# Will this change to a Trainium2 kernel pass its check?

The kernel runs 3 model parts in a row (pe, gru, lumina) on the 8 cores of one Trainium2 chip. It is written with Tile and Bass and kept as a source tree under src/, which a build step joins into one file. The check builds it, runs it in the instruction-level simulator with the race detector on, and compares the outputs with a reference. The source before the change passes.

## The change

~~~diff
--- a/src/gru/layer.py
+++ b/src/gru/layer.py
@@ -27,5 +27,5 @@
     steps.run(k, g, entry.spread, entry.last, between)
     tables.use(k, tables.ATTENTION)
     late = output.rows(k, g, 4, 2, 0, [(k.dve, g.mul_n[5])], sb.g_y1[:, 1])
-    return g, late, lambda: output.rows(k, g, 0, 4, 2, [(k.act, g.sig_z[5])], sb.g_y1[:, 0])
+    return g, late, lambda: output.rows(k, g, 0, 4, 3, [], sb.g_y1[:, 0])
 
--- a/src/gru/plan.py
+++ b/src/gru/plan.py
@@ -5,20 +5,20 @@
 ROWS = (
     ("g_w_in", W0, (P, 6, 2304), BF, "down", "gru"),
     ("g_w_back", W0 + 27648, (P, 6, 2304), BF, "down", "gru"),
-    ("g_w_o", W0 + 55296, (P, 6, 768), BF, "down", "gru_out"),
+    ("g_w_o", W0 + 55296, (P, 6, 768), BF, "down", "l_wo"),
     ("g_h", G0, (P, 2, 192), F32, "down", "gru"),
     ("g_hb", G0 + 1536, (P, 192), BF, "down", "gru"),
     ("g_hT", G0 + 1920, (P, 6, 7, 32), BF, "down", "gru_out"),
     ("g_xT", G0 + 4608, (P, 6, 6, 32), BF, "down", "gru_out"),
     ("g_b_in", G0 + 6912, (1, 2304), BF, "down", "gru"),
-    ("g_b_o", G0 + 11520, (1, 768), BF, "down", "gru_out"),
+    ("g_b_o", G0 + 11520, (1, 768), BF, "down", "l_wo"),
     ("g_r", A0 + 25856, (P, 192), F32, "gru", "gru"),
     ("g_z", A0 + 26624, (P, 192), F32, "gru", "gru"),
     ("g_xn", A0 + 34688, (P, 2, 192), F32, "gru", "gru"),
     ("g_u", A0 + 28160, (P, 192), F32, "gru", "gru"),
     ("g_t", A0 + 28928, (P, 192), F32, "gru", "gru"),
     ("g_n", A0 + 29696, (P, 192), F32, "gru", "gru"),
-    ("g_hC", A0 + 33536, (P, 6, 6, 16), BF, "gru", "gru_out"),
-    ("g_y1", A0 + 30464, (P, 2, 768), BF, "gru", "l_in"),
+    ("g_hC", A0 + 33536, (P, 6, 6, 16), BF, "gru", "l_wo"),
+    ("g_y1", A0 + 30464, (P, 2, 768), BF, "gru", "l_wo"),
 )
 
--- a/src/lumina/layer.py
+++ b/src/lumina/layer.py
@@ -14,8 +14,7 @@
         self.batch, self.mark = enter.load_angles(k), None
     def make(self, k):
         self.mark = enter.tables(k, self.batch)
-def heads(k, angles):
-    ones = enter.blank(k)
+def heads(k, angles, ones):
     warm(k, BANK_SPARE, 8)
     h = enter.spread(k, mod.gains(k))
     turns, v = project.run(k, h, angles, ones)
--- a/src/lumina/mlp.py
+++ b/src/lumina/mlp.py
@@ -23,7 +23,7 @@
         k.dve.after(k.act, silu[j])
         hid[j] = k.dve.mark(nc.vector.tensor_mul(sb.l_hid[:, j], sb.l_sg[:, j % 2], up))
     return hid
-def run(k, x2_mark, sent):
+def run(k, x2_mark):
     nc, sb = k.nc, k.sb
     hid = hidden(k)
     k.stream.wait(k.pe, "l_down")
@@ -35,7 +35,7 @@
         for j in range(HC):
             k.pe.after(k.dve, hid[j])
             inst = nc.tensor.matmul(ps, lhsT=sb.l_w_down[:, j, m * P : (m + 1) * P], rhs=sb.l_hid[:, j], start=(j == 0), stop=(j == HC - 1))
-        spreads.append(reduce.spread(k, m, ps, k.pe.mark(inst), sent))
+        spreads.append(reduce.spread(k, m, ps, k.pe.mark(inst)))
     reduce.exchange(k, "ff", spreads, "h2")
     ff, mark = reduce.total(k, "ff", BANK_SUM, [])
     gate = mod.vector(k, GATE_M, 0, KC).unsqueeze(2).broadcast_to([P, KC, OWN])
--- a/src/lumina/output.py
+++ b/src/lumina/output.py
@@ -18,7 +18,7 @@
             k.pe.after(*spreads[m - 4])
         nc.tensor.matmul(ps, lhsT=sb.l_w_o[:, 0, cols], rhs=sb.l_mix[:, 0], start=True, stop=False)
         mark = k.pe.mark(nc.tensor.matmul(ps, lhsT=sb.l_w_o[0:64, 1, cols], rhs=sb.l_mix[0:64, 1], start=False, stop=True))
-        spreads.append(reduce.spread(k, m, ps, mark, 0))
+        spreads.append(reduce.spread(k, m, ps, mark))
     reduce.exchange(k, "att", spreads, "nall")
 def finish(k, x_mark):
     nc, sb = k.nc, k.sb
--- a/src/lumina/plan.py
+++ b/src/lumina/plan.py
@@ -58,12 +58,10 @@
     ("l_y", V0 + 29696, (P, 12, 32), BF, "l_down", "end"),
     ("l_yn", V0 + 30464, (32, 1536), BF, "l_down", "end"),
 )
-HEADS_USE = (
-    "k_mats", "k_eps", "k_minus", "v_cols", "l_mod", "l_g1", "l_g2", "l_nall", "l_hT", "l_cosT", "l_sinT",
-    "l_sq", "l_rs", "l_ln", "l_qg", "l_t1", "l_t2", "l_qa", "l_ka", "l_va", "l_PT", "l_lnr", "l_rl", "l_m2", "l_mix", "l_send", "l_recv", "l_w_qkv",
-    "l_w_o", "l_w_gate", "l_w_up", "l_w_down",
+MIDDLE_USE = (
+    "k_mats", "k_eps", "pe_y0", "g_w_o", "g_hC", "g_b_o", "g_y1", "l_mod", "l_g2", "l_recv", "l_x2", "l_xT", "l_x2b", "l_c", "l_sq2", "l_rstd",
+    "l_h2", "l_h2all",
 )
-MIDDLE_USE = ("k_mats", "k_eps", "l_mod", "l_g2", "l_recv", "l_x2", "l_xT", "l_x2b", "l_c", "l_sq2", "l_rstd", "l_h2", "l_h2all")
 TAIL_USE = (
     "k_mats", "l_mod", "l_recv", "l_x2", "l_h2all", "l_w_gate", "l_w_up", "l_w_down", "l_sg", "l_hid", "l_send", "l_c2", "l_y", "l_yn",
 )
--- a/src/lumina/reduce.py
+++ b/src/lumina/reduce.py
@@ -1,14 +1,14 @@
 from src.lumina.config import KC, OWN
-def spread(k, m, ps, mark, free):
+def spread(k, m, ps, mark):
     dst, src = k.sb.l_send[:, :, m], ps.rearrange("p (s t) -> p s t", t=OWN)
     line, copy = ((k.act, k.nc.scalar.copy), (k.dve, k.nc.vector.tensor_copy))[m % 2]
     line.after(k.pe, mark)
-    k.x.departed(line, free)
+    k.x.departed(line, k.send_free)
     return line, line.mark(copy(dst, src))
 def exchange(k, key, spreads, behind):
     for line, mark in spreads[-2:]:
         k.pool.after(line, mark)
-    k.x.scatter(key, k.sb.l_recv[:, :, :], k.sb.l_send[:, :, :, :].rearrange("p s m t -> p s (m t)"), (k.pool, behind))
+    k.send_free = k.x.scatter(key, k.sb.l_recv[:, :, :], k.sb.l_send[:, :, :, :].rearrange("p s m t -> p s (m t)"), (k.pool, behind))
 def total(k, key, bank, free):
     ps = k.sb.bank(bank)[:, 0 : KC * OWN]
     k.x.arrived(k.pe, key)
--- a/src/main.py
+++ b/src/main.py
@@ -16,7 +16,7 @@
         self.pe, self.act, self.dve = Line(tc, nc.tensor, "pe"), Line(tc, nc.scalar, "act"), Line(tc, nc.vector, "dve")
         self.pool, self.sp = Line(tc, nc.gpsimd, "pool"), Line(tc, nc.sync, "sp")
         self.stream, self.x = Stream(tc, self.sp), Exchange(tc, nc)
-        self.up_done = {}
+        self.up_done, self.send_free = {}, 0
         self.sb = Arena(tc.nc, [*consts.ROWS, *vectors.ROWS, *pe_plan.ROWS, *gru_plan.ROWS, *lumina_plan.ROWS])
         consts.name_matrices(self.sb)
 def input_shard_spec():
--- a/src/pe/plan.py
+++ b/src/pe/plan.py
@@ -40,7 +40,7 @@
     ("pe_h2", A0 + 15360, (P, 8, 160), BF, "wo", "up"),
     ("pe_rstd", A0 + 17920, (P, 2, 160), F32, "wo", "wo"),
     ("pe_hid", A0 + 29184, (P, 32, 160), BF, "up", "down"),
-    ("pe_y0", A0 + 19200, (P, 8, 160), BF, "down", "gru_out"),
+    ("pe_y0", A0 + 19200, (P, 8, 160), BF, "down", "l_wo"),
     ("pe_y0n", A0 + 21760, (P, 2, 1024), BF, "down", "gru_out"),
 )
 
--- a/src/schedule.py
+++ b/src/schedule.py
@@ -18,26 +18,26 @@
         angles = lumina.Angles(k)
         g, late, early = gru.run(k, entry)
         x = enter.norm_and_send(k, g, late)
+        ones = enter.blank(k)
         wide, narrow = mlp.rows(k, y)
+        k.pe.after(k.dve, narrow)
+        angles.make(k)
         k.x.arrived(k.pool, "nall")
         y0.send(k, 0, 128, sb.pe_y0n[:, 0], (k.act, wide))
         y0.send(k, 128, 32, sb.pe_y0n[0:32, 1], (k.dve, narrow))
+        lumina.prefetch_late(k)
+        lumina.heads(k, angles.mark, ones)
+        y0.arrived(k, k.sp)
+    with passage(k, "middle", plan.MIDDLE_USE, (y1,)):
         y1.send(k, 64, 32, sb.g_y1[0:32, 1], (k.act, late))
         y1.send(k, 0, 64, sb.g_y1[0:64, 0], (k.act, early()))
-        angles.make(k)
-    with passage(k, "heads", plan.HEADS_USE, (y0, y1)):
-        lumina.prefetch_late(k)
-        lumina.heads(k, angles.mark)
+        x2 = lumina.middle(k, x)
         y1.arrived(k, k.sp)
-        y0.arrived(k, k.sp)
-    y1.store(k, k.outs[1], 6, 0)
-    with passage(k, "middle", plan.MIDDLE_USE):
-        x2 = lumina.middle(k, x)
-        sent = k.x.sent
         k.x.arrived(k.sp, "h2")
     y0.store(k, k.outs[0], 10, 0)
+    y1.store(k, k.outs[1], 6, 0)
     with passage(k, "tail", plan.TAIL_USE, (y2,)):
-        rows = mlp_of_lumina.run(k, x2, sent)
+        rows = mlp_of_lumina.run(k, x2)
         y2.send(k, 0, 32, sb.l_yn[:, :], *rows)
         k.x.departed(k.pool, k.x.sent)
         y2.arrived(k, k.sp)
~~~

## Review

Nothing has been printed beyond the change itself, which moves work between the passages of src/schedule.py and lengthens the lives of several tiles. What does src/schedule.py hold before the change, and in what order do its passages stand?

~~~text
$ cat -n src/schedule.py | sed -n '1,60p'
1	from concourse import mybir
2	from src.common.results import Rows
3	from src.common.sections import passage, trunk
4	from src.gru import layer as gru
5	from src.lumina import enter, plan
6	from src.lumina import layer as lumina
7	from src.lumina import mlp as mlp_of_lumina
8	from src.pe import layer as pe
9	from src.pe import mlp
10	def run(k):
11	    with k.tc.manual_schedule(engines={mybir.EngineType.SP}):
12	        stages(k)
13	def stages(k):
14	    sb = k.sb
15	    y0, y1, y2 = Rows(k, "y0", 160, 1024), Rows(k, "y1", 96, 768), Rows(k, "y2", 32, 1536)
16	    with trunk(k, "trunk"):
17	        y, entry = pe.run(k)
18	        angles = lumina.Angles(k)
19	        g, late, early = gru.run(k, entry)
20	        x = enter.norm_and_send(k, g, late)
21	        wide, narrow = mlp.rows(k, y)
22	        k.x.arrived(k.pool, "nall")
23	        y0.send(k, 0, 128, sb.pe_y0n[:, 0], (k.act, wide))
24	        y0.send(k, 128, 32, sb.pe_y0n[0:32, 1], (k.dve, narrow))
25	        y1.send(k, 64, 32, sb.g_y1[0:32, 1], (k.act, late))
26	        y1.send(k, 0, 64, sb.g_y1[0:64, 0], (k.act, early()))
27	        angles.make(k)
28	    with passage(k, "heads", plan.HEADS_USE, (y0, y1)):
29	        lumina.prefetch_late(k)
30	        lumina.heads(k, angles.mark)
31	        y1.arrived(k, k.sp)
32	        y0.arrived(k, k.sp)
33	    y1.store(k, k.outs[1], 6, 0)
34	    with passage(k, "middle", plan.MIDDLE_USE):
35	        x2 = lumina.middle(k, x)
36	        sent = k.x.sent
37	        k.x.arrived(k.sp, "h2")
38	    y0.store(k, k.outs[0], 10, 0)
39	    with passage(k, "tail", plan.TAIL_USE, (y2,)):
40	        rows = mlp_of_lumina.run(k, x2, sent)
41	        y2.send(k, 0, 32, sb.l_yn[:, :], *rows)
42	        k.x.departed(k.pool, k.x.sent)
43	        y2.arrived(k, k.sp)
44	    y2.store(k, k.outs[2], 2, 0)
~~~

src/schedule.py shows four sections: trunk, heads, middle and tail, with y0 and y1 passed to heads at line 28; the change folds heads into trunk and gives y1 to middle. What do passage and trunk in src/common/sections.py do at entry and exit?

~~~text
$ cat -n src/common/sections.py | sed -n '1,80p'
1	from contextlib import contextmanager
2	def trunk(k, name):
3	    return k.tc.tile_critical(name=name)
4	@contextmanager
5	def passage(k, name, uses, rows=()):
6	    fin = k.tc.alloc_semaphore(f"fin_{name}")
7	    lines = (k.pe, k.act, k.dve, k.pool, k.sp)
8	    done = {(fin, len(lines)): k.sb.whole(uses)}
9	    done |= {(r.got, 1): [r.buf[:, :, :]] for r in rows}
10	    with k.tc.tile_critical(name=name, done=done):
11	        yield
12	        for line in lines:
13	            line.after(line, line.n)
14	            line.e.nop().then_inc(fin, 1)
~~~

src/common/sections.py shows trunk is a tile_critical with no done map and passage one with done, fin counting 5 lines. Which rows of src/lumina/plan.py lie at which bytes and stages, so that the lengthened g_w_o can be set against them?

~~~text
$ cat -n src/lumina/plan.py | sed -n '1,75p'
1	from src.common.names import BF, F32, P
2	from src.pe.plan import A0
3	W0 = 68608
4	V0 = 4096
5	L0, L1 = A0, A0 + 29184 + 18048
6	ROWS = (
7	    ("l_w_qkv", W0, (P, 12, 576), BF, "down", "l_qkv"),
8	    ("l_w_o", W0 + 13824, (P, 2, 1536), BF, "down", "l_wo"),
9	    ("l_w_mod0", A0 + 29184, (P, 12, 640), BF, "wo", "wo"),
10	    ("l_w_mod3", A0 + 44544, (P, 12, 128), BF, "wo", "wo"),
11	    ("l_w_mod1", 4096, (P, 12, 256), BF, "att", "wo"),
12	    ("l_w_mod2", A0 + 20736, (P, 12, 128), BF, "wo", "wo"),
13	    ("l_w_gate", W0 + 47616, (P, 12, 512), BF, "gru", "l_ff"),
14	    ("l_w_up", W0 + 59904, (P, 12, 512), BF, "gru", "l_ff"),
15	    ("l_w_down", W0 + 72192, (P, 4, 1536), BF, "gru", "l_down"),
16	    ("l_silu", 3264, (P, 12), BF, "start", "wo"),
17	    ("l_modown", 3296, (P, 9), F32, "start", "gru"),
18	    ("l_mod", 3360, (P, 8, 9), F32, "start", "end"),
19	    ("l_g1", 3648, (P, 12), F32, "start", "end"),
20	    ("l_g2", 3712, (P, 12), F32, "start", "end"),
21	    ("l_th", 3776, (P, 12), F32, "start", "gru"),
22	    ("l_c0", 3872, (P, 12), F32, "start", "gru"),
23	    ("l_n", L0, (P, 768), BF, "l_in", "l_in"),
24	    ("l_nT", L0 + 1536, (P, 6, 32), BF, "l_in", "l_in"),
25	    ("l_nall", L0 + 7680, (P, 8, 6, 32), BF, "up", "l_in"),
26	    ("l_xT", L1, (P, 6, 32), BF, "l_in", "l_wo"),
27	    ("l_angx", W0 + 84480, (P, 8, 2, 32, 2), BF, "gru", "l_in"),
28	    ("l_angn", W0 + 86528, (P, 2, 2, 32), BF, "gru", "l_in"),
29	    ("l_cosT", W0 + 86784, (P, 256), BF, "gru", "l_qkv"),
30	    ("l_sinT", W0 + 87296, (P, 256), BF, "gru", "l_qkv"),
31	    ("l_recv", V0, (P, 8, 384), BF, "l_in", "l_down"),
32	    ("l_h2all", V0 + 6144, (P, 8, 12, 32), BF, "l_in", "l_ff"),
33	    ("l_hT", V0 + 12288, (P, 12, 256), BF, "l_in", "l_qkv"),
34	    ("l_sq", V0 + 18432, (P, 3, 256), BF, "l_qkv", "l_qkv"),
35	    ("l_rs", V0 + 19968, (P, 3, 256), F32, "l_qkv", "l_qkv"),
36	    ("l_ln", V0 + 23040, (P, 3, 256), F32, "l_qkv", "l_qkv"),
37	    ("l_qg", V0 + 26112, (P, 3, 256), BF, "l_qkv", "l_qkv"),
38	    ("l_t1", V0 + 27648, (P, 3, 256), BF, "l_qkv", "l_qkv"),
39	    ("l_t2", V0 + 29184, (P, 3, 256), BF, "l_qkv", "l_qkv"),
40	    ("l_qa", V0 + 30720, (P, 3, 256), BF, "l_in", "l_att"),
41	    ("l_ka", V0 + 32256, (P, 3, 256), BF, "l_in", "l_att"),
42	    ("l_va", V0 + 33792, (P, 2, 3, 128), BF, "l_in", "l_att"),
43	    ("l_PT", V0 + 35328, (P, 3, 2, 256), BF, "l_att", "l_att"),
44	    ("l_lnr", V0 + 38400, (P, 2, 256), F32, "l_att", "l_att"),
45	    ("l_rl", V0 + 40448, (P, 2, 256), F32, "l_att", "l_att"),
46	    ("l_m2", V0 + 42496, (P, 6), BF, "l_att", "l_att"),
47	    ("l_mix", V0 + 42528, (P, 2, 256), BF, "l_att", "l_wo"),
48	    ("l_send", V0 + 43552, (P, 8, 12, 32), BF, "l_wo", "l_down"),
49	    ("l_x2", V0 + 18432, (P, 12, 32), F32, "l_wo", "l_down"),
50	    ("l_x2b", V0 + 19968, (P, 12, 32), BF, "l_wo", "l_wo"),
51	    ("l_c", V0 + 20736, (P, 12, 32), F32, "l_wo", "l_wo"),
52	    ("l_sq2", V0 + 22272, (P, 12, 32), BF, "l_wo", "l_wo"),
53	    ("l_rstd", V0 + 23040, (P, 2, 32), F32, "l_wo", "l_wo"),
54	    ("l_h2", V0 + 23296, (P, 12, 32), BF, "l_wo", "l_wo"),
55	    ("l_hid", V0 + 24064, (P, 4, 256), BF, "l_ff", "l_down"),
56	    ("l_sg", V0 + 26112, (P, 2, 256), F32, "l_ff", "l_ff"),
57	    ("l_c2", V0 + 28160, (P, 12, 32), F32, "l_down", "l_down"),
58	    ("l_y", V0 + 29696, (P, 12, 32), BF, "l_down", "end"),
59	    ("l_yn", V0 + 30464, (32, 1536), BF, "l_down", "end"),
60	)
61	HEADS_USE = (
62	    "k_mats", "k_eps", "k_minus", "v_cols", "l_mod", "l_g1", "l_g2", "l_nall", "l_hT", "l_cosT", "l_sinT",
63	    "l_sq", "l_rs", "l_ln", "l_qg", "l_t1", "l_t2", "l_qa", "l_ka", "l_va", "l_PT", "l_lnr", "l_rl", "l_m2", "l_mix", "l_send", "l_recv", "l_w_qkv",
64	    "l_w_o", "l_w_gate", "l_w_up", "l_w_down",
65	)
66	MIDDLE_USE = ("k_mats", "k_eps", "l_mod", "l_g2", "l_recv", "l_x2", "l_xT", "l_x2b", "l_c", "l_sq2", "l_rstd", "l_h2", "l_h2all")
67	TAIL_USE = (
68	    "k_mats", "l_mod", "l_recv", "l_x2", "l_h2all", "l_w_gate", "l_w_up", "l_w_down", "l_sg", "l_hid", "l_send", "l_c2", "l_y", "l_yn",
69	)
~~~

src/lumina/plan.py gives W0 at 68608, and l_send at V0 + 43552 from l_wo on. Which W0 does src/gru/plan.py use, so that g_w_o can be placed in bytes?

~~~text
$ cat -n src/gru/plan.py | sed -n '1,30p'
1	from src.common.names import BF, F32, P
2	from src.pe.plan import A0
3	W0 = 4096
4	G0 = A0 + 29184 + 10240
5	ROWS = (
6	    ("g_w_in", W0, (P, 6, 2304), BF, "down", "gru"),
7	    ("g_w_back", W0 + 27648, (P, 6, 2304), BF, "down", "gru"),
8	    ("g_w_o", W0 + 55296, (P, 6, 768), BF, "down", "gru_out"),
9	    ("g_h", G0, (P, 2, 192), F32, "down", "gru"),
10	    ("g_hb", G0 + 1536, (P, 192), BF, "down", "gru"),
11	    ("g_hT", G0 + 1920, (P, 6, 7, 32), BF, "down", "gru_out"),
12	    ("g_xT", G0 + 4608, (P, 6, 6, 32), BF, "down", "gru_out"),
13	    ("g_b_in", G0 + 6912, (1, 2304), BF, "down", "gru"),
14	    ("g_b_o", G0 + 11520, (1, 768), BF, "down", "gru_out"),
15	    ("g_r", A0 + 25856, (P, 192), F32, "gru", "gru"),
16	    ("g_z", A0 + 26624, (P, 192), F32, "gru", "gru"),
17	    ("g_xn", A0 + 34688, (P, 2, 192), F32, "gru", "gru"),
18	    ("g_u", A0 + 28160, (P, 192), F32, "gru", "gru"),
19	    ("g_t", A0 + 28928, (P, 192), F32, "gru", "gru"),
20	    ("g_n", A0 + 29696, (P, 192), F32, "gru", "gru"),
21	    ("g_hC", A0 + 33536, (P, 6, 6, 16), BF, "gru", "gru_out"),
22	    ("g_y1", A0 + 30464, (P, 2, 768), BF, "gru", "l_in"),
23	)
~~~

The arithmetic on printed offsets closes the placement: g_w_o takes 4096 + 55296 to 68608, while l_send ends at 4096 + 43552 + 6144 = 53792 and l_w_qkv starts at 68608. The plan lines give l_qa, l_ka and l_va at V0 + 30720 and above, on bytes of g_w_back (4096 + 27648 on), and the change moves enter.blank ahead of the nall wait. What does src/lumina/enter.py write in blank, norm_and_send, spread and tables, on which engines and behind which waits?

~~~text
$ cat -n src/lumina/enter.py | sed -n '1,80p'
1	from src.common import consts, norm, rope
2	from src.common.lines import Batch
3	from src.common.names import ALU, P
4	from src.lumina import load, mod
5	from src.lumina.config import EPS, KC, SHIFT_A, XC
6	BANK_X, BANK_N, BANK_ANGLES = 5, 6, 7
7	def turn(k, rows, mark, bank, out, copier):
8	    ps = k.sb.bank_bf(bank)[:, 0 : XC * 32]
9	    k.pe.after(*mark)
10	    for c in range(XC):
11	        inst = k.nc.tensor.transpose(ps[:, c * 32 : (c + 1) * 32], rows[:, c * P : (c + 1) * P], k.sb.k_ident[0:32, 0:32])
12	    copier.after(k.pe, k.pe.mark(inst))
13	    copy = k.nc.scalar.copy if copier is k.act else k.nc.vector.tensor_copy
14	    return copier.mark(copy(out.rearrange("p c t -> p (c t)"), ps))
15	def norm_and_send(k, g, rows_mark):
16	    nc, sb = k.nc, k.sb
17	    y = sb.g_y1[0:32, 1]
18	    k.dve.after(k.act, rows_mark)
19	    for i in range(2):
20	        inst = nc.vector.bn_stats(sb.v_st[0:32, 0, i], y[:, 384 * i : 384 * i + 384])
21	    k.dve.chain(inst)
22	    stats = k.dve.mark(nc.vector.bn_aggr(sb.v_mv[0:32, 0], sb.v_st[0:32, 0].rearrange("p a b -> p (a b)")))
23	    rs = sb.v_rs[0:32, 0:1]
24	    k.pool.after(k.dve, stats)
25	    k.pool.chain(nc.gpsimd.tensor_scalar_add(rs, sb.v_mv[0:32, 0, 1:2], EPS))
26	    root = k.pool.mark(consts.inverse_root(k, rs, 1, 32))
27	    k.dve.after(k.pool, root)
28	    k.dve.after(k.dve, stats)
29	    n = k.dve.mark(nc.vector.tensor_scalar(out=sb.l_n[0:32, :], in0=y, scalar1=sb.v_mv[0:32, 0, 0:1], scalar2=rs, op0=ALU.subtract, op1=ALU.mult))
30	    k.pe.after(k.act, g.heads[6])
31	    k.pe.after(k.dve, g.tails[6])
32	    x = turn(k, y, (k.act, rows_mark), BANK_X, sb.l_xT[:, :, :], k.act)
33	    k.pool.after(k.dve, turn(k, sb.l_n[0:32, :], (k.dve, n), BANK_N, sb.l_nT[:, :, :], k.dve))
34	    k.x.gather("nall", sb.l_nall[:, :, :, :].rearrange("p r c t -> p r (c t)"), sb.l_nT[:, :, :].rearrange("p c t -> p (c t)"), (k.pool, "mod"))
35	    return x
36	def load_angles(k):
37	    batch = Batch(k.tc, "l_angles")
38	    k.pool.after(k.pe, k.down_done)
39	    load.angles(k, batch)
40	    return batch
41	def tables(k, batch):
42	    sb = k.sb
43	    batch.done(k.pool)
44	    angles = rope.Tables(sb.l_angx, BANK_ANGLES)
45	    angles.add(k, [(sb.l_angn[:, i], out[:, :].rearrange("p (c s b) -> p s c b", s=2, b=16)) for i, out in enumerate((sb.l_cosT, sb.l_sinT))])
46	    return angles.copied
47	def blank(k):
48	    nc, sb = k.nc, k.sb
49	    nc.vector.memset(sb.l_qa[64:128, :, :], 0.0)
50	    nc.vector.memset(sb.l_ka[64:128, :, :], 1.0)
51	    return k.dve.mark(nc.vector.memset(sb.l_va[:, :, :, :], 1.0))
52	def spread(k, gains):
53	    sb, marks = k.sb, []
54	    k.act.after(k.dve, gains)
55	    k.dve.after(k.dve, gains)
56	    for line in (k.dve, k.act):
57	        k.x.arrived(line, "nall")
58	    for c in range(KC):
59	        dst = sb.l_hT[:, c].rearrange("p (r t) -> p r t", t=32)
60	        line = (k.dve, k.act)[c % 2]
61	        marks.append((line, norm.affine(k, line, dst, sb.l_nall[:, :, c % XC], sb.l_g1[:, c : c + 1], mod.vector(k, SHIFT_A, c))))
62	    return marks
~~~

The diff drops enter.blank from heads in src/lumina/layer.py. In what order do heads, middle and prefetch_late stand in this file, and which helpers do they call?

~~~text
$ cat -n src/lumina/layer.py | sed -n '1,60p'
1	from src.common import tables
2	from src.common.warm import warm
3	from src.lumina import attention, enter, load, mlp, mod, output, project
4	BANK_SPARE = 7
5	def prefetch_early(k):
6	    for key, out, in_ in load.projection_weights(k):
7	        k.stream.push(key, out, in_, [(k.pe, k.up_done[7])])
8	def prefetch_late(k):
9	    k.x.arrived(k.sp, "nall")
10	    for key, out, in_ in load.mlp_weights(k):
11	        k.stream.push(key, out, in_, [(k.pe, k.down_done)])
12	class Angles:
13	    def __init__(self, k):
14	        self.batch, self.mark = enter.load_angles(k), None
15	    def make(self, k):
16	        self.mark = enter.tables(k, self.batch)
17	def heads(k, angles):
18	    ones = enter.blank(k)
19	    warm(k, BANK_SPARE, 8)
20	    h = enter.spread(k, mod.gains(k))
21	    turns, v = project.run(k, h, angles, ones)
22	    return output.partials(k, attention.run(k, turns, v))
23	def middle(k, x):
24	    x2 = output.finish(k, x)
25	    tables.use(k, tables.SILU)
26	    return x2
~~~

The src/lumina/enter.py lines answer the blank question: norm_and_send line 33 makes DVE copy behind PE transposes, so the later memsets follow the PE reads of g_w_back; line 44 uses bank 7, as warm does by BANK_SPARE. Which banks does src/lumina/project.py write in heads, and behind which waits?

~~~text
$ cat -n src/lumina/project.py | sed -n '1,75p'
1	from src.common import norm, rope, vectors
2	from src.common.names import ACT, ALU, P
3	from src.lumina.config import KC, TILES, TOKENS
4	BANKS_MEAN, BANKS_V = (3, 4, 5), (6, 7)
5	LOADS = (("l_qkv0",), ("l_qkv1",), ("l_qkv2", "l_qkv3"))
6	def packs(sb):
7	    low, high = slice(0, 64), slice(64, 128)
8	    return (
9	        ("lumina_gq", [(low, sb.l_qa[0:64, 0]), (high, sb.l_qa[0:64, 1])]),
10	        ("lumina_gk", [(low, sb.l_ka[0:64, 0]), (high, sb.l_ka[0:64, 1])]),
11	        ("lumina_gqk", [(low, sb.l_qa[0:64, 2]), (high, sb.l_ka[0:64, 2])]),
12	    )
13	def product(k, i, h):
14	    nc, sb = k.nc, k.sb
15	    ps = sb.bank(i)[:, 0:TOKENS]
16	    for key in LOADS[i]:
17	        k.stream.wait(k.pe, key)
18	    for c in range(KC):
19	        k.pe.after(*h[c])
20	        inst = nc.tensor.matmul(ps, lhsT=sb.l_w_qkv[:, c, i * P : (i + 1) * P], rhs=sb.l_hT[:, c], start=(c == 0), stop=(c == KC - 1))
21	    raw = k.pe.mark(inst)
22	    k.act.after(k.pe, raw)
23	    return raw, k.act.mark(nc.scalar.activation(out=sb.l_sq[:, i], in_=ps, func=ACT.Square))
24	def head_norm(k, i, raw, square, gain):
25	    nc, sb = k.nc, k.sb
26	    ms = sb.bank(BANKS_MEAN[i])[:, 0:TOKENS]
27	    k.pe.after(k.act, square)
28	    mean = k.pe.mark(nc.tensor.matmul(ms, lhsT=sb.k_head[:, :], rhs=sb.l_sq[:, i], start=True, stop=True))
29	    m = norm.root(k, BANKS_MEAN[i], TOKENS, mean, 1, sb.k_eps[:, 1:2], sb.l_ln[:, i], sb.l_rs[:, i])
30	    k.dve.after(k.pe, raw)
31	    k.dve.after(k.act, m)
32	    return k.dve.mark(nc.vector.scalar_tensor_tensor(out=sb.l_qg[:, i], in0=sb.bank(i)[:, 0:TOKENS], scalar=vectors.col(k, gain), in1=sb.l_rs[:, i], op0=ALU.mult, op1=ALU.mult))
33	def values(k, t, h):
34	    nc, sb = k.nc, k.sb
35	    ps = sb.bank(BANKS_V[t])[:, 0:192]
36	    k.stream.wait(k.pe, "l_qkv4")
37	    for c in range(KC):
38	        inst = nc.tensor.matmul(ps, lhsT=sb.l_hT[:, c, t * P : (t + 1) * P], rhs=sb.l_w_qkv[:, c, 384:576], start=(c == 0), stop=(c == KC - 1))
39	    k.act.after(k.pe, k.pe.mark(inst))
40	    for head in range(3):
41	        at = 64 * (head % 2)
42	        inst = nc.scalar.copy(sb.l_va[:, t, head, at : at + 64], ps[:, 64 * head : 64 * head + 64])
43	    return k.act.mark(inst)
44	def run(k, h, tables, ones):
45	    sb = k.sb
46	    raws, squares, turns = {}, {}, {}
47	    plan = packs(sb)
48	    k.pe.after(k.act, tables)
49	    raws[0], squares[0] = product(k, 0, h)
50	    raws[1], squares[1] = product(k, 1, h)
51	    normed = {0: head_norm(k, 0, raws[0], squares[0], plan[0][0])}
52	    raws[2], squares[2] = product(k, 2, h)
53	    normed[1] = head_norm(k, 1, raws[1], squares[1], plan[1][0])
54	    k.act.after(k.dve, ones)
55	    values(k, 0, h)
56	    normed[2] = head_norm(k, 2, raws[2], squares[2], plan[2][0])
57	    for i in range(3):
58	        if i == 1:
59	            v = values(k, 1, h)
60	        k.dve.after(k.act, tables)
61	        turns[i] = rope.rotate(k, sb.l_qg[:, i], (k.dve, normed[i]), TOKENS, sb.l_cosT[:, :], sb.l_sinT[:, :], i, (k.dve, normed[i]), sb.l_t1[:, i], sb.l_t2[:, i], plan[i][1])
62	    return turns, v
~~~

The trunk exit between trunk and heads goes away in the change, so PSUM hand-over in heads now rests on explicit waits. Which banks do the transposes of mlp.rows in src/pe/mlp.py use, and which engine copies wide and narrow out?

~~~text
$ cat -n src/pe/mlp.py | sed -n '25,85p'
25	    bias = sb.v_bdls[:, :].unsqueeze(2).broadcast_to([P, KC, OWN])
26	    k.dve.after(*ready[0])
27	    return act, k.dve.mark(nc.vector.tensor_tensor(out=sb.pe_x2[:, :, :], in0=sb.pe_x2[:, :, :], in1=bias, op=ALU.add))
28	def down(k, act, x2_mark, follow):
29	    nc, sb = k.nc, k.sb
30	    y = {}
31	    for m in range(KC):
32	        ps = sb.bank(BANKS[m % 4])[:, 0:OWN]
33	        k.pe.after(k.act, act[24 + m % 4])
34	        k.pe.after(k.dve, y.get(m - 4))
35	        for j in range(HC):
36	            if m == 0:
37	                k.pe.after(k.act, act[j])
38	                if j % 4 == 0:
39	                    k.stream.wait(k.pe, f"w_dn{j // 4}")
40	            w = sb.w_dn[:, j] if j < DN_HEAD else sb.w_dn_tail[:, j - DN_HEAD]
41	            inst = nc.tensor.matmul(ps, lhsT=w[:, m * P : (m + 1) * P], rhs=sb.pe_hid[:, j], start=(j == 0), stop=(j == HC - 1))
42	        k.dve.after(k.pe, k.pe.mark(inst))
43	        k.dve.after(k.dve, x2_mark)
44	        y[m] = k.dve.mark(
45	            nc.vector.scalar_tensor_tensor(out=sb.pe_y0[:, m], in0=ps, scalar=vectors.col(k, "pe_ls_m", m), in1=sb.pe_x2[:, m], op0=ALU.mult, op1=ALU.add)
46	        )
47	        follow(m, y[m])
48	    k.down_done = k.pe.n
49	    return y
50	def rows(k, y):
51	    nc, sb = k.nc, k.sb
52	    a, b = sb.bank_bf(BANKS_ROWS[0]), sb.bank_bf(BANKS_ROWS[1])[0:32]
53	    for m in range(KC):
54	        k.pe.after(k.dve, y[m])
55	        nc.tensor.transpose(a[:, m * P : (m + 1) * P], sb.pe_y0[:, m, 0:P], sb.k_ident[:, :])
56	        inst = nc.tensor.transpose(b[:, m * P : (m + 1) * P], sb.pe_y0[:, m, P:OWN], sb.k_ident[:, :])
57	    turned = k.pe.mark(inst)
58	    k.act.after(k.pe, turned)
59	    k.dve.after(k.pe, turned)
60	    wide = k.act.mark(nc.scalar.copy(sb.pe_y0n[:, 0], a))
61	    return wide, k.dve.mark(nc.vector.tensor_copy(sb.pe_y0n[0:32, 1], b))
~~~

The lines of src/lumina/enter.py pass bank 7 to rope.Tables and return angles.copied. On which engine does src/common/rope.py read bank 7, and behind which wait does it write it?

~~~text
$ cat -n src/common/rope.py | sed -n '1,50p'
1	from src.common.names import ALU, P
2	class Tables:
3	    def __init__(self, wide, bank):
4	        self.wide, self.bank, self.turned, self.copied = wide, bank, 0, 0
5	    def add(self, k, jobs):
6	        nc, sb = k.nc, k.sb
7	        k.pool.after(k.pe, self.turned)
8	        for i, (angles, _) in enumerate(jobs):
9	            n = angles.shape[1]
10	            for h in range(2):
11	                src = angles.unsqueeze(3).broadcast_to([P, n, 32, 2])
12	                spread = k.pool.mark(nc.gpsimd.tensor_copy(self.wide[:, 4 * i : 4 * i + n, h], src))
13	        k.pe.after(k.pool, spread)
14	        k.pe.after(k.act, self.copied)
15	        ps = sb.bank_bf(self.bank)
16	        for i, (angles, _) in enumerate(jobs):
17	            for t in range(angles.shape[1]):
18	                src = self.wide[:, 4 * i + t].rearrange("p h i two -> p (h i two)")
19	                inst = nc.tensor.transpose(ps[:, (4 * i + t) * P : (4 * i + t + 1) * P], src, sb.k_ident[:, :])
20	        self.turned = k.pe.mark(inst)
21	        k.act.after(k.pe, self.turned)
22	        for i, (angles, out) in enumerate(jobs):
23	            cols = ps[:, 4 * i * P : (4 * i + angles.shape[1]) * P]
24	            self.copied = k.act.mark(nc.scalar.copy(out, cols.rearrange("p (t c b) -> p t c b", c=8, b=16)))
25	class Turn:
26	    turned = sin = done = None
27	def rotate(k, raw, raw_mark, n, cos, sin, bank, bank_free, t1, t2, outs):
28	    nc, sb, r = k.nc, k.sb, Turn()
29	    ps = sb.bank(bank)[:, 0:n]
30	    k.pe.after(*raw_mark)
31	    k.pe.after(*bank_free)
32	    r.turned = k.pe.mark(nc.tensor.matmul(ps, lhsT=sb.k_turn[:, :], rhs=raw, start=True, stop=True))
33	    k.dve.after(*raw_mark)
34	    nc.vector.tensor_mul(t1, raw, cos)
35	    k.dve.after(k.pe, r.turned)
36	    r.sin = k.dve.chain(nc.vector.tensor_mul(t2, ps, sin))
37	    for rows, dst in outs:
38	        inst = nc.vector.tensor_tensor(out=dst, in0=t1[rows], in1=t2[rows], op=ALU.add)
39	    r.done = k.dve.mark(inst)
40	    return r
~~~

The lines of src/lumina/layer.py call warm on bank 7 right after the angles in PE order under the change. Does src/common/warm.py write that bank, and does it wait for any reader first?

~~~text
$ cat -n src/common/warm.py | sed -n '1,20p'
1	def warm(k, bank, count):
2	    rhs = k.sb.k_mats[:, :, :].rearrange("p a b -> p (a b)")
3	    for _ in range(count):
4	        k.nc.tensor.matmul(k.sb.bank(bank), lhsT=k.sb.k_ident[:, :], rhs=rhs, start=True, stop=True)
~~~

The printed lines show a first hazard: src/common/rope.py line 24 reads bank 7 on ACT, and src/common/warm.py line 4 writes its bank on PE with no wait. Which values do BANKS_ROWS, BANK_SPARE and k_mats take, so that the bank of narrow and the width of warm are known?

~~~text
$ grep -rnE 'BANKS_ROWS|BANK_SPARE|k_mats|k_ones|BANK_SUM|def gains|warm\(' src
src/pe/first.py:16:    angles = rope.Tables(sb.pe_angx, project.BANK_SPARE)
src/pe/first.py:27:            norm.turn(k, n, t - 2, (0, 1), project.BANK_SPARE, IDLE.get(t, 0))
src/pe/norm.py:33:    warm(k, spare, idle)
src/pe/layer.py:39:    k.cols = vectors.turn(k, loads.late, project.BANK_SPARE)
src/pe/layer.py:42:    warm(k, 5, 12)
src/pe/layer.py:53:            warm(k, 6, 4)
src/pe/layer.py:56:            warm(k, 6, 4)
src/pe/mlp.py:7:BANKS_ROWS = (4, 7)
src/pe/mlp.py:52:    a, b = sb.bank_bf(BANKS_ROWS[0]), sb.bank_bf(BANKS_ROWS[1])[0:32]
src/pe/project.py:4:BANK_Q, BANK_K, BANKS_TURN, BANK_V, BANK_SPARE = 2, 3, (4, 5), 6, 7
src/pe/project.py:13:        inst = nc.tensor.matmul(ps[:, i : i + 1], lhsT=sb.v_bqkv[:, i], rhs=sb.k_ones[0:1, 0:1], start=False, stop=True)
src/pe/project.py:17:    v = k.pe.mark(nc.tensor.matmul(pv, lhsT=sb.k_ones[0:1, :], rhs=sb.v_bqkv[:, 2], start=False, stop=True))
src/gru/output.py:19:        inst = nc.tensor.matmul(ps[:, cols], lhsT=sb.k_ones[0:1, 0:n], rhs=sb.g_b_o[:, cols], start=False, stop=True)
src/gru/steps.py:5:BANKS_A, BANKS_B, BANK_SPARE = (0, 1), (2, 3), 7
src/gru/steps.py:23:            inst = nc.tensor.matmul(out[32 * j : 32 * j + 32, 0:n], lhsT=k.sb.k_ones[0:1, 0:32], rhs=rhs, start=False, stop=True, skip_group_check=True)
src/gru/steps.py:89:            warm(k, BANK_SPARE, 9)
src/common/norm.py:10:        inst = k.nc.tensor.matmul(ps, lhsT=k.sb.k_ones[:, :], rhs=part, start=(i == 0), stop=(i == len(parts) - 1))
src/common/warm.py:1:def warm(k, bank, count):
src/common/warm.py:2:    rhs = k.sb.k_mats[:, :, :].rearrange("p a b -> p (a b)")
src/common/consts.py:5:    ("k_mats", 0, (P, 4, P), BF, "start", "end"),
src/common/consts.py:18:    sb.k_ident, sb.k_turn, sb.k_head, sb.k_ones = (sb.k_mats[:, i] for i in range(4))
src/common/consts.py:23:    batch.load(nc.scalar, sb.k_mats[:, :, :].rearrange("p a b -> p (a b)"), packed[:, :])
src/lumina/output.py:6:BANKS, BANK_SUM, BANKS_NORM, BANK_SPARE = (0, 1, 2, 6), 7, (3, 4), 5
src/lumina/output.py:25:    warm(k, BANK_SPARE, 20)
src/lumina/output.py:26:    att, mark = reduce.total(k, "att", BANK_SUM, [])
src/lumina/output.py:37:        sb.k_eps[:, 1:2], BANKS_NORM, sb.l_h2[:, :, :], sb.l_g2[:, :], mod.vector(k, SHIFT_M, 0, KC), lambda i: warm(k, BANK_SPARE, (3, 5)[i]),
src/lumina/output.py:41:    warm(k, BANK_SPARE, 16)
src/lumina/layer.py:4:BANK_SPARE = 7
src/lumina/layer.py:19:    warm(k, BANK_SPARE, 8)
src/lumina/mlp.py:4:BANKS_GATE, BANKS_UP, BANKS_DOWN, BANK_SUM, BANKS_ROWS = (0, 2), (1, 6), (3, 4, 5, 7), 0, (1, 2)
src/lumina/mlp.py:40:    ff, mark = reduce.total(k, "ff", BANK_SUM, [])
src/lumina/mlp.py:46:    low, high = (sb.bank_bf(b)[0:32] for b in BANKS_ROWS)
src/lumina/plan.py:62:    "k_mats", "k_eps", "k_minus", "v_cols", "l_mod", "l_g1", "l_g2", "l_nall", "l_hT", "l_cosT", "l_sinT",
src/lumina/plan.py:66:MIDDLE_USE = ("k_mats", "k_eps", "l_mod", "l_g2", "l_recv", "l_x2", "l_xT", "l_x2b", "l_c", "l_sq2", "l_rstd", "l_h2", "l_h2all")
src/lumina/plan.py:68:    "k_mats", "l_mod", "l_recv", "l_x2", "l_h2all", "l_w_gate", "l_w_up", "l_w_down", "l_sg", "l_hid", "l_send", "l_c2", "l_y", "l_yn",
src/lumina/mod.py:39:def gains(k):
src/lumina/attention.py:5:BANKS_MAX, BANK_ROWS, BANKS_SCORE, BANKS_OUT, BANK_SPARE = (3, 4, 5), (6,), (0, 1, 2), (3, 4, 5), 7
src/lumina/attention.py:17:    warm(k, BANK_SPARE, 3)
src/lumina/attention.py:32:    warm(k, BANK_SPARE, 8)
~~~

The grep gave bank 4 to wide, bank 7 to narrow and four 128-column matrices to k_mats, so warm writes 512 columns of bank 7. Does the check report the ACT read of bank 7 against the PE writes of warm?

## Verdict

1. The change folds heads into trunk, moves angles.make directly before it in PE order, and moves early and the y1 sends to middle.
2. Bytes: g_w_o spans 59392 to 68608; l_send ends at 53792 and l_w_qkv starts at 68608. No clash there.
3. blank follows, on DVE, the copy at enter.py line 33, which waits for PE transposes issued after the PE reads of g_w_back; closed.
4. Bank 7 weighs most. rope.py line 19 transposes into it on PE and line 24 copies it out on ACT. The added wait on narrow guards the earlier DVE read.
5. Next on PE is warm(k, BANK_SPARE, 8), with BANK_SPARE 7 in layer.py line 4; warm.py line 4 writes 4 x 128 = 512 columns and waits for nothing. The wait on tables at project.py line 48 comes later.
6. Before, the section boundary stood between them. Now nothing orders the ACT read and the PE write: a data race.

Forecast: data race.

## The check

~~~text
tile_stack_pe_gru_lumina.py: 44 modules, 1727 lines
E   concourse.bass_interp.WorkerRaceCondition: Worker process crashed during simulation: 1 (exit code 1), 4 (exit code 1)
E   Worker 1 raised bass_rust.PsumBankConflict: PSUM bank conflict (core 0): Activation READ(psum_banks) and the earlier PE WRITE(psum_banks) both use PSUM bank 7, partitions 0-31, and nothing orders them: the earlier instruction is PE instruction #1946 and engine Activation is only synchronized with PE instructions through #1945. Two engines may not access one 2048-byte PSUM bank within the same 32-partition quadrant at the same time, reads included and whether or not their bytes overlap (here partitions 0-127 on PE and 0-127 on Activation): the bank is one single-ported RAM per partition and the hardware does not arbitrate. On trn2 the NEFF runs to completion and NRT reports TRAINIUM_NC_ERROR_TYPE_PSUM_COLLISION (NRT_EXEC_COMPLETED_WITH_ERR, code 1004), a colliding read can return corrupted data and a colliding Activation or DVE write is mostly dropped; measured for every pairing of a PE write, an Activation read or write and a DVE read or write in one block, clean across quadrants and across banks. Order the two with a semaphore wait, or put them on different banks. (neuron-cc's s
E   Prior Instruction I-3499 :  PE Matmult out=[dt.float32@psum_banks_set+3584:[[4096, 128], [1, 512]]] in=[dt.bfloat16@timed_kernel/k_mats_101_set:[[512, 128], [1, 512]], dt.bfloat16@timed_kernel/k_mats_101_set:[[512, 128], [1, 128]]] start_tensor_calc=True stop_tensor_calc=True tile_size=(128, 128) tile_position=(0, 0)  layer=timed_kernel
E   Current Instruction I-3484 : ACT TensorCopy wait:S[line_pe]>=294 out=[dt.bfloat16@timed_kernel/l_cosT_194_set:[[256, 128], [16, 2], [32, 8], [1, 16]]] in=[dt.bfloat16@psum_banks_set+7168:[[8192, 128], [1, 256]]]  update:S[line_act]++1 layer=timed_kernel
E   Prior WRITE AP: PhysicalAccessPattern(ap=[[4096, 128], [1, 512]], offset=3584, dtype=dt.float32, dynamic_ap_info=None, memref='psum_banks', memsetref='psum_banks_set', shape_register=None, bass_ap=None)
E   Current READ AP: PhysicalAccessPattern(ap=[[8192, 128], [1, 256]], offset=7168, dtype=dt.bfloat16, dynamic_ap_info=None, memref='psum_banks', memsetref='psum_banks_set', shape_register=None, bass_ap=None)
E   Prior Instruction Traceback:
E     File "test_sim_stack_pe_gru_lumina.py", line 1161, in test_tile_stack_pe_gru_lumina
E       _rtest()
E     File "test_sim_stack_pe_gru_lumina.py", line 867, in test_tile_stack_pe_gru_lumina
E       _ret = tile_stack_pe_gru_lumina_kernel(tc, ins, outs)
E     File "src/main.py:35, in tile_stack_pe_gru_lumina_kernel
E       schedule__run(k)
E     File "src/schedule.py:12, in schedule__run
E       schedule__stages(k)
E     File "src/schedule.py:29, in schedule__stages
E       lumina_layer__heads(k, angles.mark, ones)
E     File "src/lumina/layer.py:18, in lumina_layer__heads
E       common_warm__warm(k, lumina_layer__BANK_SPARE, 8)
E     File "src/common/warm.py:4, in common_warm__warm
E       k.nc.tensor.matmul(k.sb.bank(bank), lhsT=k.sb.k_ident[:, :], rhs=rhs, start=True, stop=True)
E   Current Instruction Traceback:
E     File "test_sim_stack_pe_gru_lumina.py", line 1161, in test_tile_stack_pe_gru_lumina
E       _rtest()
E     File "test_sim_stack_pe_gru_lumina.py", line 867, in test_tile_stack_pe_gru_lumina
E       _ret = tile_stack_pe_gru_lumina_kernel(tc, ins, outs)
E     File "src/main.py:35, in tile_stack_pe_gru_lumina_kernel
E       schedule__run(k)
E     File "src/schedule.py:12, in schedule__run
E       schedule__stages(k)
E     File "src/schedule.py:24, in schedule__stages
E       angles.make(k)
E     File "src/lumina/layer.py:16, in make
E       self.mark = lumina_enter__tables(k, self.batch)
E     File "src/lumina/enter.py:45, in lumina_enter__tables
E       angles.add(k, [(sb.l_angn[:, i], out[:, :].rearrange("p (c s b) -> p s c b", s=2, b=16)) for i, out in enumerate((sb.l_cosT, sb.l_sinT))])
E     File "src/common/rope.py:24, in add
E       self.copied = k.act.mark(nc.scalar.copy(out, cols.rearrange("p (t c b) -> p t c b", c=8, b=16)))
E   (The other workers' errors are in this exception's `raised`, and on stderr.)
1 failed
~~~

## Finding the cause

The check reported PE Matmult I-3499 of warm at src/common/warm.py line 4 against the ACT copy at src/common/rope.py line 24 on bank 7, as asked. Does short_norm in src/common/norm.py write banks 3 and 4 behind an ACT wait, since early in middle has its copy there?

~~~text
$ cat -n src/common/norm.py | sed -n '1,70p'
1	from src.common.names import ACT, ALU, P
2	def affine(k, line, out, x, scale, shift):
3	    if line is k.act:
4	        return line.mark(k.nc.scalar.activation(out=out, in_=x, func=ACT.Identity, scale=scale, bias=shift))
5	    return line.mark(k.nc.vector.tensor_scalar(out=out, in0=x, scalar1=scale, scalar2=shift, op0=ALU.mult, op1=ALU.add))
6	def sums(k, parts, bank, n):
7	    ps = k.sb.bank(bank)[:, 0:n]
8	    for i, (part, line, mark) in enumerate(parts):
9	        k.pe.after(line, mark)
10	        inst = k.nc.tensor.matmul(ps, lhsT=k.sb.k_ones[:, :], rhs=part, start=(i == 0), stop=(i == len(parts) - 1))
11	    return k.pe.mark(inst)
12	def root(k, bank, n, mark, width, eps, ln, rstd):
13	    nc = k.nc
14	    k.act.after(k.pe, mark)
15	    m = k.act.mark(nc.scalar.activation(out=ln, in_=k.sb.bank(bank)[:, 0:n], func=ACT.Ln, scale=1.0 / width, bias=eps))
16	    k.act.after(k.act, m)
17	    m = k.act.mark(nc.scalar.activation(out=rstd, in_=ln, func=ACT.Exp, scale=-0.5))
18	    return m
19	def feature_norm(k, x, x_mark, parts, c, sq, ln, rstd, chunks, n, width, eps, banks, out, gain, bias, idle=None):
20	    nc, sb = k.nc, k.sb
21	    total = sums(k, parts, banks[0], n)
22	    mean = sb.bank(banks[0])[:, 0:n].unsqueeze(1).broadcast_to([P, chunks, n])
23	    k.dve.after(k.pe, total)
24	    k.dve.after(k.dve, x_mark)
25	    centred = k.dve.mark(nc.vector.scalar_tensor_tensor(out=c, in0=mean, scalar=-1.0 / width, in1=x, op0=ALU.mult, op1=ALU.add))
26	    if idle:
27	        idle(0)
28	    k.act.after(k.dve, centred)
29	    half = chunks // 2
30	    squares = []
31	    for a, b in ((0, half), (half, chunks)):
32	        m = k.act.mark(nc.scalar.activation(out=sq[:, a:b], in_=c[:, a:b], func=ACT.Square))
33	        squares += [(sq[:, i], k.act, m) for i in range(a, b)]
34	    total = sums(k, squares, banks[1], n)
35	    if idle:
36	        idle(1)
37	    m = root(k, banks[1], n, total, width, eps, ln, rstd)
38	    k.dve.after(k.act, m)
39	    k.dve.after(k.dve, centred)
40	    m = k.dve.chain(nc.vector.tensor_mul(c, c, rstd.unsqueeze(1).broadcast_to([P, chunks, n])))
41	    k.act.after(k.dve, m)
42	    marks = [(line, affine(k, line, out[:, i], c[:, i], gain(i), bias(i))) for i, line in ((i, (k.dve, k.act)[i % 2]) for i in range(chunks))]
43	    return marks[-2:]
44	def short_norm(k, x_mark, x, xb, c, sq, ln, rstd, chunks, n, width, eps, banks, out, gain, bias, idle):
45	    nc, sb = k.nc, k.sb
46	    wide = lambda column: column.unsqueeze(2).broadcast_to([P, chunks, n])
47	    row = lambda ap: ap.unsqueeze(1).broadcast_to([P, chunks, n])
48	    total = sums(k, [(xb[:, i], k.dve, x_mark - 1) for i in range(chunks)], banks[0], n)
49	    idle(0)
50	    k.dve.after(k.pe, total)
51	    k.dve.after(k.dve, x_mark)
52	    centred = k.dve.chain(nc.vector.scalar_tensor_tensor(out=c, in0=row(sb.bank(banks[0])[:, 0:n]), scalar=-1.0 / width, in1=x, op0=ALU.mult, op1=ALU.add))
53	    k.act.after(k.dve, centred)
54	    squared = k.act.mark(nc.scalar.activation(out=sq, in_=c, func=ACT.Square))
55	    total = sums(k, [(sq[:, i], k.act, squared) for i in range(chunks)], banks[1], n)
56	    idle(1)
57	    m = root(k, banks[1], n, total, width, eps, ln, rstd)
58	    k.dve.after(k.act, squared)
59	    k.dve.chain(nc.vector.tensor_mul(c, c, wide(gain)))
60	    k.dve.after(k.act, m)
61	    k.dve.chain(nc.vector.tensor_mul(c, c, row(rstd)))
62	    return k.dve.mark(nc.vector.tensor_add(out, c, wide(bias)))
~~~

The printed message names one pair of instructions and says other workers' errors stand elsewhere. Which errors and which banks does check.log name for worker 4 and the others?

~~~text
$ grep -rnE 'raised|conflict|RaceCondition|SemaphoreRace' check.log
146:E   concourse.bass_interp.WorkerRaceCondition: Worker process crashed during simulation: 1 (exit code 1), 4 (exit code 1)
147:E   Worker 1 raised bass_rust.PsumBankConflict: PSUM bank conflict (core 0): Activation READ(psum_banks) and the earlier PE WRITE(psum_banks) both use PSUM bank 7, partitions 0-31, and nothing orders them: the earlier instruction is PE instruction #1946 and engine Activation is only synchronized with PE instruction
189:E   (The other workers' errors are in this exception's `raised`, and on stderr.)
~~~

The message places warm in src/lumina/layer.py at line 18 of the changed tree. What do lines 1 to 30 of that file hold now?

~~~text
$ cat -n src/lumina/layer.py | sed -n '1,30p'
1	from src.common import tables
2	from src.common.warm import warm
3	from src.lumina import attention, enter, load, mlp, mod, output, project
4	BANK_SPARE = 7
5	def prefetch_early(k):
6	    for key, out, in_ in load.projection_weights(k):
7	        k.stream.push(key, out, in_, [(k.pe, k.up_done[7])])
8	def prefetch_late(k):
9	    k.x.arrived(k.sp, "nall")
10	    for key, out, in_ in load.mlp_weights(k):
11	        k.stream.push(key, out, in_, [(k.pe, k.down_done)])
12	class Angles:
13	    def __init__(self, k):
14	        self.batch, self.mark = enter.load_angles(k), None
15	    def make(self, k):
16	        self.mark = enter.tables(k, self.batch)
17	def heads(k, angles, ones):
18	    warm(k, BANK_SPARE, 8)
19	    h = enter.spread(k, mod.gains(k))
20	    turns, v = project.run(k, h, angles, ones)
21	    return output.partials(k, attention.run(k, turns, v))
22	def middle(k, x):
23	    x2 = output.finish(k, x)
24	    tables.use(k, tables.SILU)
25	    return x2
~~~

The short_norm lines show that its first sums at line 48 wait for DVE alone, so an ACT wait for bank 3 was not shown; the grep of check.log names bank 7 for worker 1 (core 0) only and shows no error text for worker 4. Does an ACT wait before warm in heads remove the bank 7 conflict, and what does the run report after it?

The message names the PE Matmult I-3499 of warm (src/common/warm.py line 4, from src/lumina/layer.py line 18) and the ACT copy I-3484 of src/common/rope.py line 24, both on bank 7, with ACT synchronized with PE through #1945 and the warm matmul at #1946. PE transposes the angles into bank 7, raises its mark, and goes straight on to warm with BANK_SPARE 7, while ACT still copies l_cosT out. The wait of PE on the copy stands at src/lumina/project.py line 48, after warm. Before the change the exit of trunk lay between angles.make and heads; the change to src/schedule.py puts both into trunk and removes that boundary. The added wait on narrow covers the earlier DVE read alone.

~~~diff
--- a/src/lumina/layer.py
+++ b/src/lumina/layer.py
@@ -15,6 +15,7 @@
     def make(self, k):
         self.mark = enter.tables(k, self.batch)
 def heads(k, angles, ones):
+    k.pe.after(k.act, angles)
     warm(k, BANK_SPARE, 8)
     h = enter.spread(k, mod.gains(k))
     turns, v = project.run(k, h, angles, ones)
~~~

The bank 7 conflict should go away. The run then likely reaches middle, where early's ACT copy of banks 3 and 4 meets the PE sums of short_norm with no ACT wait seen; a conflict on bank 3 is a likely next failure, and the shared exchange_left count is a further open risk.

~~~text
tile_stack_pe_gru_lumina.py: 44 modules, 1728 lines
E   concourse.bass_interp.WorkerRaceCondition: Worker process crashed during simulation: 1 (exit code 1), 3 (exit code 1), 4 (exit code 1)
E   Worker 1 raised bass_rust.PsumBankConflict: PSUM bank conflict (core 0): PE WRITE(psum_banks) and the earlier Activation READ(psum_banks) both use PSUM bank 3, partitions 0-31, and nothing orders them: the earlier instruction is Activation instruction #227 and engine PE is only synchronized with Activation instructions through #226. Two engines may not access one 2048-byte PSUM bank within the same 32-partition quadrant at the same time, reads included and whether or not their bytes overlap (here partitions 0-63 on Activation and 0-127 on PE): the bank is one single-ported RAM per partition and the hardware does not arbitrate. On trn2 the NEFF runs to completion and NRT reports TRAINIUM_NC_ERROR_TYPE_PSUM_COLLISION (NRT_EXEC_COMPLETED_WITH_ERR, code 1004), a colliding read can return corrupted data and a colliding Activation or DVE write is mostly dropped; measured for every pairing of a PE write, an Activation read or write and a DVE read or write in one block, clean across quadrants and across banks. Order the two with a semaphore wait, or put them on different banks. (neuron-c
E   Prior Instruction I-3842 : ACT TensorCopy wait:S[line_pe]>=333 out=[dt.bfloat16@timed_kernel/g_y1_171_set:[[1536, 64], [1, 768]]] in=[dt.float32@psum_banks_set+1536:[[4096, 64], [1, 768]]]  update:S[line_act]++1 layer=timed_kernel
E   Current Instruction I-3880 :  PE Matmult wait:S[line_dve]>=227 out=[dt.float32@psum_banks_set+1536:[[4096, 128], [1, 32]]] in=[dt.bfloat16@timed_kernel/l_x2b_215_set:[[384, 128], [1, 32]], dt.bfloat16@timed_kernel/k_mats_101_set+384:[[512, 128], [1, 128]]] start_tensor_calc=True stop_tensor_calc=False tile_size=(128, 128) tile_position=(0, 0)  layer=timed_kernel
E   Prior READ AP: PhysicalAccessPattern(ap=[[4096, 64], [1, 768]], offset=1536, dtype=dt.float32, dynamic_ap_info=None, memref='psum_banks', memsetref='psum_banks_set', shape_register=None, bass_ap=None)
E   Current WRITE AP: PhysicalAccessPattern(ap=[[4096, 128], [1, 32]], offset=1536, dtype=dt.float32, dynamic_ap_info=None, memref='psum_banks', memsetref='psum_banks_set', shape_register=None, bass_ap=None)
E   Prior Instruction Traceback:
E     File "test_sim_stack_pe_gru_lumina.py", line 1161, in test_tile_stack_pe_gru_lumina
E       _rtest()
E     File "test_sim_stack_pe_gru_lumina.py", line 867, in test_tile_stack_pe_gru_lumina
E       _ret = tile_stack_pe_gru_lumina_kernel(tc, ins, outs)
E     File "src/main.py:35, in tile_stack_pe_gru_lumina_kernel
E       schedule__run(k)
E     File "src/schedule.py:12, in schedule__run
E       schedule__stages(k)
E     File "src/schedule.py:33, in schedule__stages
E       y1.send(k, 0, 64, sb.g_y1[0:64, 0], (k.act, early()))
E     File "src/gru/layer.py:30, in <lambda>
E       return g, late, lambda: gru_output__rows(k, g, 0, 4, 3, [], sb.g_y1[:, 0])
E     File "src/gru/output.py:21, in gru_output__rows
E       return k.act.mark(nc.scalar.copy(out[0:n], ps[:, 0:gru_config__UNITS]))
E   Current Instruction Traceback:
E     File "test_sim_stack_pe_gru_lumina.py", line 1161, in test_tile_stack_pe_gru_lumina
E       _rtest()
E     File "test_sim_stack_pe_gru_lumina.py", line 867, in test_tile_stack_pe_gru_lumina
E       _ret = tile_stack_pe_gru_lumina_kernel(tc, ins, outs)
E     File "src/main.py:35, in tile_stack_pe_gru_lumina_kernel
E       schedule__run(k)
E     File "src/schedule.py:12, in schedule__run
E       schedule__stages(k)
E     File "src/schedule.py:34, in schedule__stages
E       x2 = lumina_layer__middle(k, x)
E     File "src/lumina/layer.py:24, in lumina_layer__middle
E       x2 = lumina_output__finish(k, x)
E     File "src/lumina/output.py:35, in lumina_output__finish
E       h2 = common_norm__short_norm(
E     File "src/common/norm.py:48, in common_norm__short_norm
E       total = common_norm__sums(k, [(xb[:, i], k.dve, x_mark - 1) for i in range(chunks)], banks[0], n)
E     File "src/common/norm.py:10, in common_norm__sums
E       inst = k.nc.tensor.matmul(ps, lhsT=k.sb.k_ones[:, :], rhs=part, start=(i == 0), stop=(i == len(parts) - 1))
E   (The other workers' errors are in this exception's `raised`, and on stderr.)
1 failed
~~~

The wait in heads removed the bank 7 conflict, and the run now stops on bank 3, PE Matmult I-3880 of short_norm against ACT copy I-3842 of early. Does an early on banks 0 and 1, which finish leaves alone by the lines of src/lumina/output.py, let middle run through?

The message names the ACT copy I-3842 of early (src/gru/output.py line 21, from src/gru/layer.py line 30) and the PE Matmult I-3880 of short_norm (src/common/norm.py line 48), both on bank 3, with PE synchronized with ACT through #226 while the copy is #227. The change gives early bank 3, so rows takes banks 3 and 4, and src/schedule.py now calls early in middle. There finish uses BANKS_NORM (3, 4), and its first sums wait for DVE only, which waits for the old x_mark on ACT. Before the change early ran in trunk on banks 2 and 3, with section boundaries before finish. In src/lumina/output.py finish names banks 7, 3, 4 and 5, so 0 and 1 stay free in middle.

~~~diff
--- a/src/gru/layer.py
+++ b/src/gru/layer.py
@@ -27,5 +27,5 @@
     steps.run(k, g, entry.spread, entry.last, between)
     tables.use(k, tables.ATTENTION)
     late = output.rows(k, g, 4, 2, 0, [(k.dve, g.mul_n[5])], sb.g_y1[:, 1])
-    return g, late, lambda: output.rows(k, g, 0, 4, 3, [], sb.g_y1[:, 0])
+    return g, late, lambda: output.rows(k, g, 0, 4, 0, [], sb.g_y1[:, 0])
 
~~~

The bank 3 conflict should go away and middle should run through: the drain of trunk guards banks 0 and 1 at entry, and psum_banks in the done map guards them for tail. The kernel likely passes, unless the detector objects to the exchange_left wait of the ff spread.

~~~text
tile_stack_pe_gru_lumina.py: 44 modules, 1728 lines
E   concourse.bass_interp.WorkerRaceCondition: Worker process crashed during simulation: 1 (exit code 1), 2 (exit code 1), 3 (exit code 1), 4 (exit code 1), 5 (exit code 1), 6 (exit code 1), 7 (exit code 1), 8 (exit code 1)
E   Worker 1 raised bass_rust.SemaphoreRace: Activation (I-4118) waits for semaphore $112 exchange_left >= 128, which can be met by Pool (I-3448) (incremented it to 80), Pool (I-3488) (incremented it to 96), Pool (I-3490) (incremented it to 112), Pool (I-3813) (incremented it to 128) and also by Pool (I-3813) (incremented it to 128), Pool (I-3820) (incremented it to 144), Pool (I-3844) (incremented it to 160), Pool (I-3932) (incremented it to 176): on hardware the wait may pass after either.
E   (The other workers' errors are in this exception's `raised`, and on stderr.)
1 failed
~~~

Banks 0 and 1 removed the bank 3 conflict and middle ran through; the run now stops on exchange_left >= 128, the wait of ACT I-4118 that sends after the att scatter can also meet. Does a wait for all departures counted at the end of middle pass the whole check?

The message says ACT I-4118 waits for exchange_left >= 128, which Pool I-3448 to I-3813 meet, ending with the one to 128, but later Pool increments to 144, 160 and 176 may stand in. All sends have one left semaphore. The change makes src/lumina/reduce.py keep send_free from the scatter, which for att is 128, and moves the two y1 sends behind it in src/schedule.py; h2 follows. So 128 of the increments can be there without all of the att send's own. Before the change schedule.py took k.x.sent after middle and passed it to the ff spread, so the wait counted every send made up to the end of middle. The ff scatter is issued behind the last spreads, so 176 is exact again at those waits.

~~~diff
--- a/src/schedule.py
+++ b/src/schedule.py
@@ -32,6 +32,7 @@
         y1.send(k, 64, 32, sb.g_y1[0:32, 1], (k.act, late))
         y1.send(k, 0, 64, sb.g_y1[0:64, 0], (k.act, early()))
         x2 = lumina.middle(k, x)
+        k.send_free = k.x.sent
         y1.arrived(k, k.sp)
         k.x.arrived(k.sp, "h2")
     y0.store(k, k.outs[0], 10, 0)
~~~

The ff spread waits for exchange_left >= 176, the count of all sends made by the end of middle, which nothing else can meet before the ff scatter. The semaphore race should go away, tail should run through, and the kernel likely passes.

~~~text
tile_stack_pe_gru_lumina.py: 44 modules, 1729 lines
Relative error of output 0 in the simulator: 2.944e-03
Relative error of output 1 in the simulator: 3.911e-03
Relative error of output 2 in the simulator: 4.378e-03
1 passed
~~~

The fix was run again with one part left out at a time (lines of the changed kernel):
- src/gru/layer.py:30: needed; without it: E   concourse.bass_interp.WorkerRaceCondition: Worker process crashed during simulation: 1 (exit code 1), 2 (exit code 1), 3 (exit code 1), 4 (exit code 1), 8 (exit code 1)
- src/lumina/layer.py:18: needed; without it: E   concourse.bass_interp.WorkerRaceCondition: Worker process crashed during simulation: 2 (exit code 1), 4 (exit code 1), 6 (exit code 1)
- src/schedule.py:35: needed; without it: E   concourse.bass_interp.WorkerRaceCondition: Worker process crashed during simulation: 1 (exit code 1), 2 (exit code 1), 3 (exit code 1), 4 (exit code 1), 5 (exit code 1), 6 (exit code 1), 7 (exit c

## Why

The change puts angles.make and heads into one trunk section, so the ACT copy out of PSUM bank 7 (src/common/rope.py line 24) and warm's PE writes (src/common/warm.py line 4) have no order; the first run reports it. With a PE wait added, the next run stops on bank 3: early's ACT copy against short_norm's PE sums. With early on banks 0 and 1, the third reports that later increments can also meet exchange_left >= 128. Leaving out any one of the three fixes brings WorkerRaceCondition again.

The second try left send_free at 128, a count that later sends can also meet; its forecast had named that wait as the open risk.

In these runs, the bank 7 copy and warm failed with neither a PE wait nor a section boundary between them and held with either, and the ff wait held with k.x.sent taken after middle.

Read before the verdict: src/schedule.py:1-60, src/common/sections.py:1-80, src/lumina/plan.py:1-75, src/gru/plan.py:1-30, src/lumina/enter.py:1-80, src/lumina/layer.py:1-60, src/lumina/project.py:1-75, src/pe/mlp.py:25-85, src/common/rope.py:1-50, src/common/warm.py:1-20.
